# Will this change to a Trainium2 kernel pass its check?

The kernel runs 3 model parts in a row (internvit, dcn, santa) on the 8 cores of one Trainium2 chip. It is written with Tile and Bass and kept as a source tree under src/, which a build step joins into one file. The check builds it, runs it in the instruction-level simulator with the race detector on, and compares the outputs with a reference. The source before the change passes.

## The change

~~~diff
--- a/src/internvit/ln1.py
+++ b/src/internvit/ln1.py
@@ -8,25 +8,25 @@
 DVE_COPIES = (3, 5)
 def start_loads(k, f, v):
     ins, x = k.ins, k.ins[cfg.N + "x"]
-    quarter = lambda i: f.load(f.sp, k.sems.x[i], v.xs[i][:], x[256 * i : 256 * i + 256, :].rearrange("(p t) c -> p t c", t=2))
-    v.loaded = [quarter(0)]
-    f.finish(v.loaded[0], v.xs[0])
+    for i, n in enumerate(("g_a", "b_a")):
+        f.load(f.sp, k.sems.early, v.gb[:, i, :], ins[cfg.N + n].rearrange("(p j) -> p j", p=P))
     for b, n in enumerate("qkv"):
-        f.finish(f.load(f.sp, k.sems.w[b], v.wraw[:, b], ins[cfg.N + "w_" + n].rearrange("(p j) c -> p j c", p=P)), v.wraw)
-    for i in range(1, 4):
-        f.finish(quarter(i), v.xs[i])
-    for i, n in enumerate(("g_a", "b_a")):
-        f.load(f.act, k.sems.early, v.gb[:, i, :], ins[cfg.N + n].rearrange("(p j) -> p j", p=P))
-    for b, n in enumerate("qkv"):
-        e = f.load(f.act, k.sems.early, v.brow[0:1, b, :], ins[cfg.N + "b_" + n].rearrange("(o c) -> o c", o=1))
-    xl = f.load(f.act, k.sems.own[0], v.xl[:], x[bass.ds(k.apid * P, P), :])
+        e = f.load(f.sp, k.sems.early, v.brow[0:1, b, :], ins[cfg.N + "b_" + n].rearrange("(o c) -> o c", o=1))
+    xl = f.load(f.sp, k.sems.own[0], v.xl[:], x[bass.ds(k.spid * P, P), :])
+    v.loaded = []
+    for i in range(4):
+        v.loaded.append(f.load(f.sp, k.sems.x[i], v.xs[i][:], x[256 * i : 256 * i + 256, :].rearrange("(p t) c -> p t c", t=2)))
+        f.finish(v.loaded[i], v.xs[i])
+        if i == 0:
+            for b, n in enumerate("qkv"):
+                f.finish(f.load(f.sp, k.sems.w[b], v.wraw[:, b], ins[cfg.N + "w_" + n].rearrange("(p j) c -> p j c", p=P)), v.wraw)
     f.finish(k.late.load(f, f.act, k.sems.late), v.pk1)
     return xl, e
 def statistics(k, v):
     nc, c, pp = k.nc, k.c, k.arena.pp
     with k.flows.section("vit_statistics") as f:
+        nc.scalar.preload_act_table_set(LOG_EXP)
         xl, e = start_loads(k, f, v)
-        nc.scalar.preload_act_table_set(LOG_EXP)
         fixed_parts(k, f, v)
         warm(k, pp[1][:, 0, :], 36)
         m = f.dve.tick(nc.vector.memset(v.bsel[:], 0.0))
--- a/src/setup.py
+++ b/src/setup.py
@@ -26,7 +26,7 @@
     v.xs = [getattr(v, f"xs{i}") for i in range(4)]
     k.late = Pack(k, vit.LATE, v.pk1, v.cols1, v.cols1b)
     k.tail = Pack(k, dcn.COLUMNS + santa.COLUMNS, d.pk2, d.cols2)
-    k.pid, k.spid, k.apid = (e.partition_id() for e in (k.nc.vector, k.nc.sync, k.nc.scalar))
+    k.pid, k.spid = k.nc.vector.partition_id(), k.nc.sync.partition_id()
     return v, m, d, s
 def arrivals(v, m, d, s):
     return [v.srall, v.gotA, v.gotB, *(getattr(m, n + h) for n in "hg" for h in "AB"), d.yT, d.flags, d.x1allA, d.d2gotA, d.x1allB, d.d2gotB, d.stallA, d.stallB, d.h2allA, d.h2allB, s.st3all, s.yall, s.every0, s.every1a, s.every1b, s.got0, s.got1, *s.every2a, *s.every2b]
~~~

## Review

The change moves the loads of g_a, b_a, the biases and xl from f.act to f.sp in start_loads and drops k.apid. What do the loads, their readers and their waits look like in src/internvit/ln1.py?

~~~text
$ cat -n src/internvit/ln1.py | sed -n '1,80p'
1	import concourse.bass as bass
2	from src.internvit import config as cfg
3	from src.common.norm import aggregate
4	from src.common.norm import statistics as statistics_of
5	from src.common.pe import warm
6	from src.common.types import ACT, LOG_EXP, P
7	ROWS = 9
8	DVE_COPIES = (3, 5)
9	def start_loads(k, f, v):
10	    ins, x = k.ins, k.ins[cfg.N + "x"]
11	    quarter = lambda i: f.load(f.sp, k.sems.x[i], v.xs[i][:], x[256 * i : 256 * i + 256, :].rearrange("(p t) c -> p t c", t=2))
12	    v.loaded = [quarter(0)]
13	    f.finish(v.loaded[0], v.xs[0])
14	    for b, n in enumerate("qkv"):
15	        f.finish(f.load(f.sp, k.sems.w[b], v.wraw[:, b], ins[cfg.N + "w_" + n].rearrange("(p j) c -> p j c", p=P)), v.wraw)
16	    for i in range(1, 4):
17	        f.finish(quarter(i), v.xs[i])
18	    for i, n in enumerate(("g_a", "b_a")):
19	        f.load(f.act, k.sems.early, v.gb[:, i, :], ins[cfg.N + n].rearrange("(p j) -> p j", p=P))
20	    for b, n in enumerate("qkv"):
21	        e = f.load(f.act, k.sems.early, v.brow[0:1, b, :], ins[cfg.N + "b_" + n].rearrange("(o c) -> o c", o=1))
22	    xl = f.load(f.act, k.sems.own[0], v.xl[:], x[bass.ds(k.apid * P, P), :])
23	    f.finish(k.late.load(f, f.act, k.sems.late), v.pk1)
24	    return xl, e
25	def statistics(k, v):
26	    nc, c, pp = k.nc, k.c, k.arena.pp
27	    with k.flows.section("vit_statistics") as f:
28	        xl, e = start_loads(k, f, v)
29	        nc.scalar.preload_act_table_set(LOG_EXP)
30	        fixed_parts(k, f, v)
31	        warm(k, pp[1][:, 0, :], 36)
32	        m = f.dve.tick(nc.vector.memset(v.bsel[:], 0.0))
33	        f.dve.wait(m, e)
34	        nc.vector.tensor_copy(v.gain[:], v.gb[:, 0, :])
35	        m = f.dve.tick(nc.vector.tensor_copy(v.bsel[:, :, 3:6], v.gb[:, 1, :].unsqueeze(2).broadcast_to([P, cfg.KB, 3])))
36	        f.finish(m, v.bsel, v.gain, v.gb, v.brow)
37	        f.dve.wait(statistics_of(k, f, v.st6, v.xl, 2, xl))
38	        m = aggregate(k, f, [v.mr[:, 0:2]], [v.st6[:]])
39	        f.act.wait(m)
40	        m = f.act.tick(nc.scalar.activation(v.lnv[:], v.mr[:, 1:2], ACT.Ln, bias=c.eps6[:]))
41	        f.act.wait(m)
42	        nc.scalar.activation(v.mr[:, 1:2], v.lnv[:], ACT.Exp, scale=0.5)
43	        m = f.act.tick(nc.scalar.activation(v.mr[:, 2:3], v.lnv[:], ACT.Exp, scale=-0.5))
44	        f.dve.wait(m)
45	        m = f.dve.tick(nc.vector.tensor_copy(v.t9[:, :, 0], v.mr[:]))
46	        nc.vector.tensor_copy(v.t9[:, :, 2], v.mr[:])
47	        f.dve.wait(m)
48	        m = f.dve.tick(nc.vector.tensor_sub(v.t9[:, :, 1], v.mr[:], v.t9[:, :, 0]))
49	        turn = Turn(k, f, v)
50	        f.pe.wait(v.loaded[0])
51	        turn.block(0)
52	        turn.block(1)
53	        f.pe.wait(m)
54	        out = pp[2][0:ROWS, 0, 0:P]
55	        t = f.pe.tick(nc.tensor.matmul(out, v.t9[:].rearrange("p a b -> p (a b)"), c.ident[:], start=True, stop=True))
56	        f.dve.wait(t)
57	        m = f.dve.tick(nc.vector.tensor_copy(v.sr[0:ROWS, :], out))
58	        f.finish(m, v.sr, v.mr, v.t9, v.lnv, v.xl, v.st6, c.eps6, pp[2])
59	        f.finish(t, c.ident, c.ones, pp[1])
60	        for b, pair in ((0, pp[0]), (1, pp[3])):
61	            f.finish(turn.out[b], v.xnT, pair)
62	def fixed_parts(k, f, v):
63	    parts = ((v.va[:, 0, :, 64:128], 1.0, ()), (v.va[:, 1, :, 0:64], 1.0, (v.va,)), (v.mneg[:], 0.0, (v.mneg,)))
64	    parts += ((v.ka[64:128, :, :], 0.0, ()), (v.qa[64:128, :, :], 0.0, (v.qa,)), (v.ka[64:65, :, :], 1.0, (v.ka,)))
65	    for part, value, tensors in parts:
66	        m = f.pool.tick(k.nc.gpsimd.memset(part, value))
67	        f.pool.wait(m)
68	        f.finish(m, *tensors)
69	def own_loads(k, f, v):
70	    for i in range(2):
71	        own = f.load(f.sp, k.sems.own[1], v.xo[64 * i : 64 * i + 64, :], k.ins[cfg.N + "x"][bass.ds(k.spid * cfg.OWN + cfg.HALF * i, cfg.OWN), :])
72	    f.finish(own, v.xo)
73	class Turn:
74	    def __init__(self, k, f, v):
75	        self.k, self.f, self.v = k, f, v
76	        self.banks = [k.arena.pp[i][:].rearrange("p b (k q) -> p (b k) q", k=4) for i in (0, 3)]
77	        self.turned, self.out = {}, {}
78	    def block(self, b):
79	        f, v, nc, k = self.f, self.v, self.k.nc, self.k
80	        i, t = b // 2, b % 2
~~~

The diff removes k.apid from src/setup.py. Which lines of src/ use apid, spid, the semaphores early, own and late, or the helpers load and finish?

~~~text
$ grep -rnE 'apid|spid|sems\.(early|own|late|x|w)\b|def (load|finish|tick)' src
src/outputs.py:4:    rows = lambda out, in_: k.nc.sync.dma_start(out=out, in_=in_, cond=k.spid == 0)
src/internvit/config.py:12:def loads(ins):
src/internvit/norm2.py:42:    def finish(self):
src/internvit/ln1.py:11:    quarter = lambda i: f.load(f.sp, k.sems.x[i], v.xs[i][:], x[256 * i : 256 * i + 256, :].rearrange("(p t) c -> p t c", t=2))
src/internvit/ln1.py:15:        f.finish(f.load(f.sp, k.sems.w[b], v.wraw[:, b], ins[cfg.N + "w_" + n].rearrange("(p j) c -> p j c", p=P)), v.wraw)
src/internvit/ln1.py:19:        f.load(f.act, k.sems.early, v.gb[:, i, :], ins[cfg.N + n].rearrange("(p j) -> p j", p=P))
src/internvit/ln1.py:21:        e = f.load(f.act, k.sems.early, v.brow[0:1, b, :], ins[cfg.N + "b_" + n].rearrange("(o c) -> o c", o=1))
src/internvit/ln1.py:22:    xl = f.load(f.act, k.sems.own[0], v.xl[:], x[bass.ds(k.apid * P, P), :])
src/internvit/ln1.py:23:    f.finish(k.late.load(f, f.act, k.sems.late), v.pk1)
src/internvit/ln1.py:71:        own = f.load(f.sp, k.sems.own[1], v.xo[64 * i : 64 * i + 64, :], k.ins[cfg.N + "x"][bass.ds(k.spid * cfg.OWN + cfg.HALF * i, cfg.OWN), :])
src/dcn/config.py:5:def loads(ins):
src/dcn/weights.py:10:def load_rows(k, f, d, *more):
src/common/params.py:9:    def load(self, f, lane, sem):
src/common/flow.py:7:    def tick(self, ins):
src/common/flow.py:21:    def load(self, lane, sem, out, in_):
src/common/flow.py:25:    def finish(self, mark, *tensors):
src/setup.py:29:    k.pid, k.spid, k.apid = (e.partition_id() for e in (k.nc.vector, k.nc.sync, k.nc.scalar))
src/santa/config.py:5:def loads(ins):
src/build.py:158:def load(name):
~~~

The grep shows k.apid used at src/internvit/ln1.py line 22 and set at src/setup.py line 29 only. gb and brow are covered by the early mark e at ln1.py line 33, xl by its own mark. How do load, tick, wait and finish count and order accesses?

~~~text
$ cat -n src/common/flow.py | sed -n '1,80p'
1	from contextlib import contextmanager
2	ENGINES = ("pe", "act", "dve", "pool", "sp")
3	SETS = 3
4	class Lane:
5	    def __init__(self, eng, sem, section):
6	        self.eng, self.sem, self.section, self.n, self.seen = eng, sem, section, 0, {}
7	    def tick(self, ins):
8	        ins.then_inc(self.sem, 1)
9	        self.n += 1
10	        return (self.sem, self.n, self.section)
11	    def wait(self, *marks):
12	        for mark in marks:
13	            if mark is not None and mark[2] == self.section and self.seen.get(id(mark[0]), 0) < mark[1]:
14	                self.seen[id(mark[0])] = mark[1]
15	                self.eng.wait_ge(mark[0], mark[1])
16	class Flow:
17	    def __init__(self, done, lanes, section):
18	        self.done, self.lanes, self.section, self.loads = done, lanes, section, {}
19	        for name, lane in lanes.items():
20	            setattr(self, name, lane)
21	    def load(self, lane, sem, out, in_):
22	        lane.eng.dma_start(out=out, in_=in_).then_inc(sem, 16)
23	        self.loads[sem] = self.loads.get(sem, 0) + 16
24	        return (sem, self.loads[sem], self.section)
25	    def finish(self, mark, *tensors):
26	        self.done.setdefault(mark[:2], []).extend(t[:] for t in tensors)
27	    def end(self, *tensors, lanes=ENGINES):
28	        for name in lanes:
29	            if self.lanes[name].n:
30	                self.finish((self.lanes[name].sem, self.lanes[name].n), *tensors)
31	class Flows:
32	    def __init__(self, tc):
33	        nc = tc.nc
34	        self.tc, self.count = tc, 0
35	        self.engines = dict(pe=nc.tensor, act=nc.scalar, dve=nc.vector, pool=nc.gpsimd, sp=nc.sync)
36	        self.sems = [{e: tc.alloc_semaphore(f"{e}{i}") for e in ENGINES} for i in range(SETS)]
37	    @contextmanager
38	    def section(self, name):
39	        sems = self.sems[self.count % SETS]
40	        self.count += 1
41	        done = {}
42	        flow = Flow(done, {e: Lane(self.engines[e], sems[e], self.count) for e in ENGINES}, self.count)
43	        with self.tc.tile_critical(name=name, done=done):
44	            yield flow
45	            for lane in flow.lanes.values():
46	                if lane.n:
47	                    done.setdefault((lane.sem, lane.n), [])
48	            for sem, n in flow.loads.items():
49	                done.setdefault((sem, n), [])
~~~

Flow.load counts each semaphore by its own total, so early reaches 5 times 16 on either engine, and the lines show no other user of early or own[0]. The diff changes the order on the sync and scalar engines. What does src/setup.py allocate and issue before start_loads, and in which order?

~~~text
$ cat -n src/setup.py | sed -n '1,80p'
1	from types import SimpleNamespace
2	from src.common import consts
3	from src.common.params import Pack
4	from src.dcn import config as dcn
5	from src.dcn import plan as dplan
6	from src.internvit import config as vit
7	from src.internvit import plan as vplan
8	from src.santa import config as santa
9	from src.santa import plan as splan
10	SLOTS = [*range(19), 0, 1, 9]
11	def setup(k):
12	    sem, ins = k.tc.alloc_semaphore, k.ins
13	    some = lambda name, n: [sem(f"{name}{i}") for i in range(n)]
14	    k.sems = SimpleNamespace(x=some("x", 4), own=some("own", 2), w=some("w", 3), early=sem("early"), late=sem("late"), tail=sem("tail"))
15	    consts.make(k)
16	    k.stream.plan(vit.loads(ins) + dcn.loads(ins) + santa.loads(ins), SLOTS)
17	    place, over = k.arena.place, k.arena.over_slots
18	    v, m, d, s = place("vit", vplan.ENTER), place("mlp", vplan.MLP), place("dcn", dplan.PLACES), place("santa", splan.PLACES)
19	    more = [(d, place("dcn2", dplan.LATER)), (d, over("dcn3", dplan.OVER_UP, 2, 4)), (d, over("dcn4", dplan.OVER_C0, 10))]
20	    more += [(s, over("santa2", splan.OVER_UP, 2, 4)), (s, over("rows0", splan.ROWS_Y0A, 11)), (s, over("rows1", splan.ROWS_Y0B, 6))]
21	    more += [(s, over("rows2", splan.ROWS_Y1A, 7)), (s, over("rows4", splan.ROWS_Y1B, 12)), (s, over("rows3", splan.ROWS_Y2, 10))]
22	    for layer, tensors in more:
23	        vars(layer).update(vars(tensors))
24	    for n in ("y2a", "y2b", "every2a", "every2b"):
25	        setattr(s, n, [getattr(s, n + i) for i in "01"])
26	    v.xs = [getattr(v, f"xs{i}") for i in range(4)]
27	    k.late = Pack(k, vit.LATE, v.pk1, v.cols1, v.cols1b)
28	    k.tail = Pack(k, dcn.COLUMNS + santa.COLUMNS, d.pk2, d.cols2)
29	    k.pid, k.spid, k.apid = (e.partition_id() for e in (k.nc.vector, k.nc.sync, k.nc.scalar))
30	    return v, m, d, s
31	def arrivals(v, m, d, s):
32	    return [v.srall, v.gotA, v.gotB, *(getattr(m, n + h) for n in "hg" for h in "AB"), d.yT, d.flags, d.x1allA, d.d2gotA, d.x1allB, d.d2gotB, d.stallA, d.stallB, d.h2allA, d.h2allB, s.st3all, s.yall, s.every0, s.every1a, s.every1b, s.got0, s.got1, *s.every2a, *s.every2b]
~~~

The moved loads write gb, brow and xl; the loads of xs0 to xs3 and wraw stay on f.sp and now stand behind them. Where are these tiles, and the marks loaded, placed and read in src/?

~~~text
$ grep -rnE '\b(gb|brow|xl|xs|xs[0-3]|wraw|loaded|pk1|statistics|start_loads)\b' src
src/internvit/plan.py:3:    **{f"xs{i}": ([2, 1024], BF16, 4096 * i) for i in range(4)},
src/internvit/plan.py:5:    "xl": ([1024], BF16, 20480),
src/internvit/plan.py:9:    "wraw": ([3, 8, 128], BF16, 79872),
src/internvit/plan.py:29:    "pk1": ([128], BF16, 73984),
src/internvit/plan.py:31:    "gb": ([2, 8], BF16, 74592),
src/internvit/plan.py:34:    "brow": ([3, 128], BF16, 75168),
src/internvit/enter.py:59:            f.finish(mark, v.wraw)
src/internvit/enter.py:65:        f.finish(att.rowed, v.mneg, v.ws, v.brow, v.bsel, v.pk1, k.c.ones, k.c.neg, k.c.pos)
src/internvit/qkv.py:16:            nc.tensor.matmul(self.lifts, v.bsel[:, j, :], v.wraw[:, :, j, :], start=j == 0, stop=False)
src/internvit/qkv.py:17:        self.biased = f.pe.tick(nc.tensor.matmul(self.lifts, c.pos[0:1, :], v.brow[0:1, :, :], start=False, stop=False))
src/internvit/qkv.py:21:            ins = nc.vector.tensor_scalar(v.ws[:, :, j, :], v.wraw[:, :, j, :], v.gain[:, j : j + 1], None, ALU.mult)
src/internvit/ln1.py:4:from src.common.norm import statistics as statistics_of
src/internvit/ln1.py:9:def start_loads(k, f, v):
src/internvit/ln1.py:11:    quarter = lambda i: f.load(f.sp, k.sems.x[i], v.xs[i][:], x[256 * i : 256 * i + 256, :].rearrange("(p t) c -> p t c", t=2))
src/internvit/ln1.py:12:    v.loaded = [quarter(0)]
src/internvit/ln1.py:13:    f.finish(v.loaded[0], v.xs[0])
src/internvit/ln1.py:15:        f.finish(f.load(f.sp, k.sems.w[b], v.wraw[:, b], ins[cfg.N + "w_" + n].rearrange("(p j) c -> p j c", p=P)), v.wraw)
src/internvit/ln1.py:17:        f.finish(quarter(i), v.xs[i])
src/internvit/ln1.py:19:        f.load(f.act, k.sems.early, v.gb[:, i, :], ins[cfg.N + n].rearrange("(p j) -> p j", p=P))
src/internvit/ln1.py:21:        e = f.load(f.act, k.sems.early, v.brow[0:1, b, :], ins[cfg.N + "b_" + n].rearrange("(o c) -> o c", o=1))
src/internvit/ln1.py:22:    xl = f.load(f.act, k.sems.own[0], v.xl[:], x[bass.ds(k.apid * P, P), :])
src/internvit/ln1.py:23:    f.finish(k.late.load(f, f.act, k.sems.late), v.pk1)
src/internvit/ln1.py:24:    return xl, e
src/internvit/ln1.py:25:def statistics(k, v):
src/internvit/ln1.py:28:        xl, e = start_loads(k, f, v)
src/internvit/ln1.py:34:        nc.vector.tensor_copy(v.gain[:], v.gb[:, 0, :])
src/internvit/ln1.py:35:        m = f.dve.tick(nc.vector.tensor_copy(v.bsel[:, :, 3:6], v.gb[:, 1, :].unsqueeze(2).broadcast_to([P, cfg.KB, 3])))
src/internvit/ln1.py:36:        f.finish(m, v.bsel, v.gain, v.gb, v.brow)
src/internvit/ln1.py:37:        f.dve.wait(statistics_of(k, f, v.st6, v.xl, 2, xl))
src/internvit/ln1.py:50:        f.pe.wait(v.loaded[0])
src/internvit/ln1.py:58:        f.finish(m, v.sr, v.mr, v.t9, v.lnv, v.xl, v.st6, c.eps6, pp[2])
src/internvit/ln1.py:83:        x = v.xs[i][:, t, :].rearrange("p (f j) -> p j f", j=cfg.KB)
src/internvit/ln1.py:92:            f.finish(self.turned[b], v.xs[i])
src/schedule.py:20:    ln1.statistics(k, v)
src/dcn/cross1.py:3:from src.common.norm import statistics
src/dcn/cross1.py:30:            sm = statistics(k, f, st, turned, 2, tm)
src/common/params.py:15:    def turn(self, f, loaded, psum):
src/common/params.py:17:        f.pe.wait(loaded)
src/common/norm.py:3:def statistics(k, f, st, x, n, *ready):
src/setup.py:26:    v.xs = [getattr(v, f"xs{i}") for i in range(4)]
(43 lines in all)
~~~

The loads now share the sync queue. What do the documentation pages say of activation table loads, of tile_critical and of DMA queue order and depth?

~~~text
$ grep -rnE 'act_table|table set|tile_critical|partition_id|queue (depth|full)|same queue|DMA queue' docs
(library or docs, not printed)
~~~

The tile search gave offsets in src/internvit/plan.py: xl at 20480, gb at 74592, brow at 75168. Do these or any neighbour share bytes with tiles loaded at the same time?

~~~text
$ cat -n src/internvit/plan.py | sed -n '1,60p'
1	from src.common.types import BF16, F32
2	ENTER = {
3	    **{f"xs{i}": ([2, 1024], BF16, 4096 * i) for i in range(4)},
4	    "rsb": ([2, 512], F32, 16384),
5	    "xl": ([1024], BF16, 20480),
6	    "xnT": ([8, 1024], BF16, 22528),
7	    "pT": ([4, 512], BF16, 81920),
8	    "rc": ([512], F32, 86016),
9	    "wraw": ([3, 8, 128], BF16, 79872),
10	    "ws": ([3, 8, 128], BF16, 45056),
11	    "qa": ([2, 1024], BF16, 51200),
12	    "ka": ([2, 1024], BF16, 55296),
13	    "va": ([2, 8, 128], BF16, 59392),
14	    "srall": ([8, 128], BF16, 63488),
15	    "mixa": ([512], BF16, 63488),
16	    "mixb": ([512], BF16, 64512),
17	    "gotA": ([8, 64], BF16, 65536),
18	    "gotB": ([8, 64], BF16, 66560),
19	    "xo": ([1024], BF16, 67584),
20	    "xb": ([8, 128], F32, 69632),
21	    "lift": ([384], BF16, 69632),
22	    "head": ([384], BF16, 70400),
23	    "tail": ([384], F32, 71168),
24	    "sr": ([128], BF16, 72704),
25	    "bsel": ([8, 9], BF16, 72960),
26	    "rscol": ([8], F32, 73120),
27	    "lnv": ([1], F32, 73152),
28	    "t9": ([3, 3], BF16, 73184),
29	    "pk1": ([128], BF16, 73984),
30	    "gain": ([8], F32, 74496),
31	    "gb": ([2, 8], BF16, 74592),
32	    "cols1": ([64], F32, 74656),
33	    "cols1b": ([64], BF16, 74912),
34	    "brow": ([3, 128], BF16, 75168),
35	    "st6": ([2, 6], F32, 76000),
36	    "mr": ([3], F32, 76064),
37	    "mneg": ([2, 4, 72], BF16, 76512),
38	}
39	MLP = {
40	    "hA": ([2, 8, 64], BF16, 79872),
41	    "xhA": ([8, 64], BF16, 49152),
42	    "xhB": ([8, 64], BF16, 82944),
43	    "sqA": ([8, 64], BF16, 50176),
44	    "sqB": ([8, 64], BF16, 84992),
45	    "rsA": ([64], F32, 73728),
46	    "rsB": ([64], F32, 86272),
47	    "x2A": ([8, 64], F32, 40960),
48	    "cA": ([8, 64], F32, 43008),
49	    "x2B": ([8, 64], F32, 45056),
50	    "cB": ([8, 64], F32, 47104),
51	    "sA": ([8, 64], BF16, 49152),
52	    "sB": ([8, 64], BF16, 50176),
53	    "hid": ([16, 128], BF16, 51200),
54	    "y0A": ([8, 64], BF16, 59392),
55	    "y0B": ([8, 64], BF16, 60416),
56	    "y0r": ([512], BF16, 61440),
57	    "hB": ([2, 8, 64], BF16, 67584),
58	    "ob": ([8], F32, 77664),
59	    "db": ([8], F32, 77696),
60	    "gA": ([8, 64], BF16, 77824),
~~~

The plan lines put pT (81920) over wraw (79872 to 86016), which the change leaves alone, and keep gb, brow and xl apart from loaded tiles. The document search pointed to 02-tile.md lines 86 to 140. What does a critical section wait for and signal?

~~~text
$ cat -n docs/trainium-docs/programming-models/02-tile.md | sed -n '76,155p'
(library or docs, not printed)
~~~

The statistics call on v.xl passes the mark xl. How does src/common/norm.py wait for it?

~~~text
$ grep -rnE . src/common/norm.py
1:from src.common.pe import accumulate
2:from src.common.types import ACT, ALU, P
3:def statistics(k, f, st, x, n, *ready):
4:    f.dve.wait(*ready)
5:    width = x.shape[1] // n
6:    for i in range(n):
7:        ins = k.nc.vector.bn_stats(st[:, i, :], x[:, i * width : (i + 1) * width])
8:    return f.dve.tick(ins)
9:def aggregate(k, f, mv, parts):
10:    for out, part in zip(mv, parts, strict=True):
11:        ins = k.nc.vector.bn_aggr(out, part)
12:    return f.dve.tick(ins)
13:def inverse_root(k, f, rs, var, eps, ready, scale=1.0):
14:    nc = k.nc
15:    f.act.wait(ready)
16:    m = f.act.tick(nc.scalar.activation(rs, var, ACT.Ln, bias=eps[:], scale=scale))
17:    f.act.wait(m)
18:    return f.act.tick(nc.scalar.activation(rs, rs, ACT.Exp, scale=-0.5))
19:def column_sums(k, f, out, x, ready):
20:    f.pe.wait(ready)
21:    return f.pe.tick(accumulate(k, out, ((k.c.ones[:], x[:, j, :]) for j in range(x.shape[1]))))
22:def center(k, f, c, x, sums, width, sq, helper, *ready):
23:    nc, n = k.nc, x.shape[1]
24:    f.dve.wait(*ready)
25:    bc = sums.unsqueeze(1).broadcast_to([P, n, sums.shape[1]])
26:    cm = f.dve.tick(nc.vector.scalar_tensor_tensor(c[:], bc, -1.0 / width, x[:], ALU.mult, ALU.add))
27:    helper.wait(cm)
28:    if helper is f.act:
29:        return cm, f.act.tick(nc.scalar.activation(sq[:], c[:], ACT.Square))
30:    return cm, helper.tick(helper.eng.tensor_tensor(sq[:], c[:], c[:], ALU.mult))
~~~

The document search pointed to 05-dma-engines.md lines 402 to 427. What order holds between DMAs that two engines or one engine issues?

~~~text
$ cat -n docs/trainium-docs/engines/05-dma-engines.md | sed -n '398,450p'
(library or docs, not printed)
~~~

Two DMAs on one engine are unordered in the DMA page, and the reads of the loaded tiles wait on marks at ln1.py lines 33, 37 and 50. The wraw and brow readers lie in src/internvit/qkv.py lines 16 to 21. Do these have any in-section wait, or do they rely on the finish keys from the earlier section?

~~~text
$ cat -n src/internvit/qkv.py | sed -n '1,50p'
1	from src.internvit import config as cfg
2	from src.internvit.ln1 import ROWS
3	from src.common.pe import accumulate
4	from src.common.types import ALU, P
5	class Project:
6	    def __init__(self, k, f, v):
7	        self.k, self.f, self.v, self.done = k, f, v, {}
8	        rows = v.srall[0:ROWS].rearrange("p r c -> p (r c)")
9	        self.halves = [rows[:, cfg.HALF * h : cfg.HALF * (h + 1)].rearrange("p (n t) -> p t n", t=2) for h in range(2)]
10	    def rows(self, half, b):
11	        return self.halves[half][:, b // 2, P * (b % 2) : P * (b % 2) + P]
12	    def bias_rows(self, bank):
13	        f, v, nc, c = self.f, self.v, self.k.nc, self.k.c
14	        self.lifts = bank[0:ROWS, 0:384]
15	        for j in range(cfg.KB):
16	            nc.tensor.matmul(self.lifts, v.bsel[:, j, :], v.wraw[:, :, j, :], start=j == 0, stop=False)
17	        self.biased = f.pe.tick(nc.tensor.matmul(self.lifts, c.pos[0:1, :], v.brow[0:1, :, :], start=False, stop=False))
18	    def scale_weights(self):
19	        f, v, nc = self.f, self.v, self.k.nc
20	        for j in range(cfg.KB):
21	            ins = nc.vector.tensor_scalar(v.ws[:, :, j, :], v.wraw[:, :, j, :], v.gain[:, j : j + 1], None, ALU.mult)
22	        self.scaled = f.dve.tick(ins)
23	    def lift(self):
24	        f, v, nc, c, out = self.f, self.v, self.k.nc, self.k.c, self.lifts
25	        f.pe.wait(self.scaled)
26	        for j in range(cfg.KB):
27	            ins = nc.tensor.matmul(out, c.neg[:], v.ws[:, :, j, :], start=False, stop=j == cfg.KB - 1)
28	        m = f.pe.tick(ins)
29	        f.dve.wait(m)
30	        nc.vector.tensor_copy(v.head[0:ROWS, :], out)
31	        m = f.dve.tick(nc.vector.tensor_scalar(v.tail[0:ROWS, :], out, c.rest[0:ROWS, :], None, ALU.mult))
32	        f.dve.wait(m)
33	        self.const = f.dve.tick(nc.vector.scalar_tensor_tensor(v.lift[0:ROWS, :], v.head[0:ROWS, :], c.turn[0:ROWS, :], v.tail[0:ROWS, :], ALU.mult, ALU.add))
34	    def inverses(self, banks, columns):
35	        f, v, nc, c = self.f, self.v, self.k.nc, self.k.c
36	        for half in range(2):
37	            m = f.pe.tick(nc.tensor.matmul(banks[half], c.invs[0:ROWS, :], self.halves[half], start=True, stop=True))
38	            f.act.wait(m)
39	            self.spreadable = f.act.tick(nc.scalar.copy(v.rsb[:, half, :], banks[half]))
40	        for b in range(8):
41	            ins = nc.tensor.matmul(columns[:, b : b + 1], self.rows(b // 4, b % 4), c.inv[0:ROWS, :], start=True, stop=True)
42	        m = f.pe.tick(ins)
43	        f.dve.wait(m)
44	        self.columns = f.dve.tick(nc.vector.tensor_copy(v.rscol[:], columns[:, 0:8]))
45	    def heads(self, i, half, bank, xt):
46	        f, v, nc = self.f, self.v, self.k.nc
47	        s = slice(half * cfg.HALF, (half + 1) * cfg.HALF)
48	        f.pe.wait(self.scaled, *xt, self.const)
49	        terms = [(v.ws[:, i, j, :], v.xnT[:, j, s]) for j in range(cfg.KB)]
50	        return f.pe.tick(accumulate(self.k, bank, terms + [(v.lift[0:ROWS, P * i : P * (i + 1)], self.halves[half])]))
~~~

No in-section waits guard wraw and brow in qkv.py, so finish marks do. Placement of const, vit and slot memory is still open. How does src/common/arena.py place the layers, and can ring slots meet the tiles written by the moved loads?

~~~text
$ grep -rnE . src/common/arena.py
1:from types import SimpleNamespace
2:from concourse import mybir
3:from src.common.types import BF16, F32, P
4:SLOTS, SLOT_BYTES = 15, 8192
5:CONST_BYTES = 1536
6:LATE_SLOTS, LATE_AT = 4, 8192
7:RING_AT = 0
8:CONST_AT = RING_AT + SLOTS * SLOT_BYTES
9:WORK_AT = CONST_AT + CONST_BYTES
10:WORK_BYTES = 86 * 1024
11:TOTAL = WORK_AT + WORK_BYTES
12:SIZE = {F32: 4, BF16: 2}
13:class Arena:
14:    def __init__(self, nc, stack):
15:        self.nc = nc
16:        base = -(-nc.sbuf_base // 32) * 32
17:        stack.enter_context(nc.sbuf_tensor("arena", [P, TOTAL + 32], mybir.dt.uint8))
18:        assert base + TOTAL <= nc.sbuf_usable_end
19:        self.base = base
20:        self.ring = [self._at(f"ring{i}", [SLOT_BYTES // 2], BF16, RING_AT + i * SLOT_BYTES) for i in range(SLOTS)]
21:        self.ring += [self._at(f"ring{SLOTS + i}", [SLOT_BYTES // 2], BF16, WORK_AT + LATE_AT + i * SLOT_BYTES) for i in range(LATE_SLOTS)]
22:        self.pp = [nc.alloc_psum_tensor(f"pp{i}", [P, 2, 512], F32) for i in range(4)]
23:    def over_slots(self, layer, places, slot, n=1):
24:        return self.place(layer, places, RING_AT + slot * SLOT_BYTES, n * SLOT_BYTES)
25:    def _at(self, name, free, dtype, offset):
26:        return self.nc.alloc_sbuf_tensor_at(name, [P, *free], dtype, offset=self.base + offset)
27:    def place(self, layer, places, area=WORK_AT, limit=WORK_BYTES):
28:        out = SimpleNamespace()
29:        for name, (free, dtype, offset) in places.items():
30:            size = SIZE[dtype]
31:            for n in free:
32:                size *= n
33:            assert offset % 32 == 0 and offset + size <= limit, (layer, name, offset, size)
34:            setattr(out, name, self._at(f"{layer}_{name}", free, dtype, area + offset))
35:        return out
~~~

Ring16 starts 8192 + 8192 = 16384 into the work area and covers xl at 20480; its finish mark is a DVE tick after the read, unchanged. start_loads has no SP wait. How does the check come out?

## Verdict

1. The change issues the g_a, b_a, bias and xl loads on SP ahead of xs0, puts the ACT table preload ahead of the pk1 load, and drops k.apid, whose one use was ln1.py line 22.
2. Counts: flow.py lines 21 to 24 count per semaphore, not per engine. early still reaches 5 x 16 = 80, and the last mark e still asks for 80; own[0] reaches 16. The grep over src/ shows no other user of either.
3. Reads: DVE waits for e at ln1.py line 33 before gb, and for xl through line 37 and norm.py line 4. brow is read in qkv.py line 17 in the next section; line 36 lists it under a DVE tick after the wait for e. xs0 keeps line 50, xs1 to xs3 and wraw keep their finish marks.
4. Memory: offsets stay. Ring16 covers 16384 to 24576 of the work area, so xl at 20480; line 58 still lists xl under a DVE tick after its read.
5. Order: start_loads writes no wait of its own on SP or ACT, and the DMAs that DVE waits for (e and xl) stand behind no wait of the section. The preload precedes Ln at line 40 and names no tile.
6. Address: spid is set at setup.py line 29 and already indexes SP loads at ln1.py line 71; it likely holds the same number as apid.
7. The greatest risk is the shared early count of unordered DMAs; asking for the full 80 closes it. No hazard stays open.

Forecast: passes.

## The check

~~~text
tile_stack_internvit_dcn_santa.py: 36 modules, 1491 lines
Relative error of output 0 in the simulator: 2.667e-03
Relative error of output 1 in the simulator: 4.490e-03
Relative error of output 2 in the simulator: 5.117e-03
1 passed
~~~

## What the pass rests on

The changed kernel passed with relative errors of 2.667e-03, 4.490e-03 and 5.117e-03. Its moved loads of gb and brow share one count on SP, and one DVE wait for e follows. What does the check report when only e is taken out of that wait?

The wait f.dve.wait(m, e) in statistics of src/internvit/ln1.py holds DVE until early has reached 80, when all five loads of gb and brow have landed. Tile adds no waits between accesses inside a section, so nothing else orders the SP loads before the DVE copies from gb. It also carries the finish mark under which brow is listed for the next section. Without e, DVE should read gb with no order to its DMA writes, and the race detector should name that tile.

~~~diff
--- a/src/internvit/ln1.py
+++ b/src/internvit/ln1.py
@@ -30,7 +30,7 @@
         fixed_parts(k, f, v)
         warm(k, pp[1][:, 0, :], 36)
         m = f.dve.tick(nc.vector.memset(v.bsel[:], 0.0))
-        f.dve.wait(m, e)
+        f.dve.wait(m)
         nc.vector.tensor_copy(v.gain[:], v.gb[:, 0, :])
         m = f.dve.tick(nc.vector.tensor_copy(v.bsel[:, :, 3:6], v.gb[:, 1, :].unsqueeze(2).broadcast_to([P, cfg.KB, 3])))
         f.finish(m, v.bsel, v.gain, v.gb, v.brow)
~~~

A data race is likely: the run should end with RaceCondition on vit_gb, between an SP DMA write and the DVE tensor_copy into gain at line 34.

~~~text
tile_stack_internvit_dcn_santa.py: 36 modules, 1491 lines
E   concourse.bass_interp.WorkerRaceCondition: Worker process crashed during simulation: 1 (exit code 1), 2 (exit code 1), 3 (exit code 1), 4 (exit code 1), 5 (exit code 1), 6 (exit code 1), 7 (exit code 1), 8 (exit code 1)
E   Worker 1 raised bass_rust.RaceCondition: Single-core race (core 0)
E   READ(timed_kernel/vit_gb_180) without proper synchronization with prior op WRITE(timed_kernel/vit_gb_180) that updates early to 16, but this READ only waited on early >= 0. The prior op is SDMA packets on HWDGE queue of SP (qSPDynamicHW) engines 0,1,2,3,4,5,6,7,8,9,10,11,12,13,14,15 (#0 on engine 0).
E   Prior Instruction I-285 :  SP DMACopy out=[dt.bfloat16@timed_kernel/vit_gb_180_set:[[16, 128], [1, 8]]] in=[dt.bfloat16@internvit_g_a_set:[[8, 128], [1, 8]]] queue=qSPDynamicHW mode=Copy oob_is_err=True cce_op=AluOpType.bypass single_packet=False ant_dge_precooked=True  update:S[early]+=16 layer=timed_kernel
E   Current Instruction I-355 : DVE TensorCopy wait:S[dve1]>=1 out=[dt.float32@timed_kernel/vit_gain_179_set:[[8, 128], [1, 8]]] in=[dt.bfloat16@timed_kernel/vit_gb_180_set:[[16, 128], [1, 8]]]  layer=timed_kernel
E   Prior WRITE AP: PhysicalAccessPattern(ap=[[16, 128], [1, 8]], offset=0, dtype=dt.bfloat16, dynamic_ap_info=None, memref='timed_kernel/vit_gb_180', memsetref='timed_kernel/vit_gb_180_set', shape_register=None, bass_ap=None)
E   Current READ AP: PhysicalAccessPattern(ap=[[16, 128], [1, 8]], offset=0, dtype=dt.bfloat16, dynamic_ap_info=None, memref='timed_kernel/vit_gb_180', memsetref='timed_kernel/vit_gb_180_set', shape_register=None, bass_ap=None)
E   Shadow view of prior WRITE:5
E   Shadow view of current READ:5
E   Prior Instruction Traceback:
E     File "test_sim_stack_internvit_dcn_santa.py", line 1161, in test_tile_stack_internvit_dcn_santa
E       _rtest()
E     File "test_sim_stack_internvit_dcn_santa.py", line 867, in test_tile_stack_internvit_dcn_santa
E       _ret = tile_stack_internvit_dcn_santa_kernel(tc, ins, outs)
E     File "src/main.py:23, in tile_stack_internvit_dcn_santa_kernel
E       schedule__run(k)
E     File "src/schedule.py:16, in schedule__run
E       schedule__internvit(k, line, v, m, d, s, att)
E     File "src/schedule.py:20, in schedule__internvit
E       internvit_ln1__statistics(k, v)
E     File "src/internvit/ln1.py:29, in internvit_ln1__statistics
E       xl, e = internvit_ln1__start_loads(k, f, v)
E     File "src/internvit/ln1.py:12, in internvit_ln1__start_loads
E       f.load(f.sp, k.sems.early, v.gb[:, i, :], ins[internvit_config__N + n].rearrange("(p j) -> p j", p=common_types__P))
E     File "src/common/flow.py:22, in load
E       lane.eng.dma_start(out=out, in_=in_).then_inc(sem, 16)
E   Current Instruction Traceback:
E     File "test_sim_stack_internvit_dcn_santa.py", line 1161, in test_tile_stack_internvit_dcn_santa
E       _rtest()
E     File "test_sim_stack_internvit_dcn_santa.py", line 867, in test_tile_stack_internvit_dcn_santa
E       _ret = tile_stack_internvit_dcn_santa_kernel(tc, ins, outs)
E     File "src/main.py:23, in tile_stack_internvit_dcn_santa_kernel
E       schedule__run(k)
E     File "src/schedule.py:16, in schedule__run
E       schedule__internvit(k, line, v, m, d, s, att)
E     File "src/schedule.py:20, in schedule__internvit
E       internvit_ln1__statistics(k, v)
E     File "src/internvit/ln1.py:34, in internvit_ln1__statistics
E       nc.vector.tensor_copy(v.gain[:], v.gb[:, 0, :])
E   caused by RuntimeError: in instruction I-355: OpDebugInfo(OpDebugInfoData { op_name: None, tensorizer_id: None, filename: Some("tile_stack_internvit_dcn_santa.py"), lineno: Some(962), bass_funcname: Some("internvit_ln1__statistics"), kernel_name: Some("test_tile_stack_internvit_dcn_santa:timed_kernel"), 
E   (The other workers' errors are in this exception's `raised`, and on stderr.)
1 failed
~~~

## Why

In src/internvit/ln1.py the change moves the five loads of gb and brow, and the load of xl, from f.act to f.sp. Flow.load in src/common/flow.py totals increments per semaphore, whichever lane issues the load, so the last mark e still asks early for 5 x 16 = 80, and f.dve.wait(m, e) still precedes the copies from gb. The changed kernel passed. With e taken out of that wait, the run ended in a RaceCondition: the DVE TensorCopy into gain read vit_gb with early waited on only to 0, against the SP load that updates early to 16. These runs do not isolate the waits for xl and brow, the earlier table preload or the switch to k.spid. In these runs the gb read held with DVE's wait for e, and raced without it.

Read before the verdict: src/internvit/ln1.py:1-80, src/common/flow.py:1-80, src/setup.py:1-80, src/internvit/plan.py:1-60, docs/trainium-docs/programming-models/02-tile.md:76-155, docs/trainium-docs/engines/05-dma-engines.md:398-450, src/internvit/qkv.py:1-50.
